# Will this change to a Trainium2 kernel pass its check?

The kernel runs 3 model parts in a row (tinyllama, hgrn, minicpm2) on the 8 cores of one Trainium2 chip. It is written with Tile and Bass and kept as a source tree under src/, which a build step joins into one file. The check builds it, runs it in the instruction-level simulator with the race detector on, and compares the outputs with a reference. The source before the change passes.

## The change

~~~diff
--- a/src/common/consts.py
+++ b/src/common/consts.py
@@ -9,7 +9,7 @@
     Buf("ones_col", (P, 1), BF16, "start", "end"),
     Buf("minus_half", (P, 1), F32, "start", "end"),
     Buf("ones_rows", (8, P), F32, "start", "end"),
-    Buf("vec_rows", (P, P), BF16, "start", "t_qkv"),
+    Buf("vec_rows", (P, P), BF16, "start", "t_mix"),
     Buf("vecs", (P, P), F32, "start", "end"),
 ]
 class Consts:
@@ -35,9 +35,9 @@
     def __init__(self, kit):
         self.kit, self.rows, self.cols, self.used, self.at = kit, kit.take("vec_rows"), kit.take("vecs"), 0, {}
         kit.nc.vector.memset(self.rows[:], 0.0)
-    def add(self, name, src, n, width=P, own=False):
+    def add(self, name, src, n, width=P):
         self.at[name] = self.used
-        self.kit.stream.small(self.rows[self.used : self.used + n, 0:width], src.rearrange("(n w) -> n w", w=width), own)
+        self.kit.stream.small(self.rows[self.used : self.used + n, 0:width], src.rearrange("(n w) -> n w", w=width))
         self.used += n
     def add_copies(self, name, src, copies):
         self.at[name] = self.used
--- a/src/common/kit.py
+++ b/src/common/kit.py
@@ -18,10 +18,11 @@
     vectors: object = None
     kept: dict = field(default_factory=dict)
     def start(self):
-        self.pid = self.nc.gpsimd.partition_id()
         self.consts = Consts(self)
         self.vectors = Vectors(self)
         self.glu_ring = Ring(self.arena, "glu_both", "glu_act")
+    def find_core(self):
+        self.pid = self.nc.sync.partition_id()
     def take(self, name):
         return self.arena.take(name)
     def bank(self, ring, shape, **kw):
--- a/src/common/stream.py
+++ b/src/common/stream.py
@@ -6,28 +6,21 @@
 class Load:
     tile: object
     moves: tuple
-    own: bool = False
 class Stream:
     def __init__(self, tc):
         self.tc, self.nc, self.turn = tc, tc.nc, 0
         self.ring = [tc.alloc_semaphore(f"stream{i}") for i in range(RING)]
     def push(self, loads, after=None):
         for load in loads:
-            if load.own:
+            sem = self.ring[self.turn % RING]
+            self.turn += 1
+            with self.tc.tile_critical(name=f"load{self.turn}", done={(sem, 16 * len(load.moves)): [load.tile[:]]}) as section:
                 for out, src in load.moves:
-                    self.nc.gpsimd.dma_start(out=out, in_=src)
-            else:
-                self._send(load, after)
-    def _send(self, load, after):
-        sem = self.ring[self.turn % RING]
-        self.turn += 1
-        with self.tc.tile_critical(name=f"load{self.turn}", done={(sem, 16 * len(load.moves)): [load.tile[:]]}) as section:
-            for out, src in load.moves:
-                self.nc.sync.dma_start(out=out, in_=src).then_inc(sem, 16)
-        if after is not None:
-            self.tc.add_manual_dep(section, after.ins.name, SYNC, reason="leave the DMA engines to the exchange")
-    def small(self, out, src, own=False):
-        (self.nc.gpsimd if own else self.nc.sync).dma_start(out=out, in_=src)
+                    self.nc.sync.dma_start(out=out, in_=src).then_inc(sem, 16)
+            if after is not None:
+                self.tc.add_manual_dep(section, after.ins.name, SYNC, reason="leave the DMA engines to the exchange")
+    def small(self, out, src):
+        self.nc.sync.dma_start(out=out, in_=src)
 def whole(tile, src):
     return Load(tile, ((tile[:], src),))
 
--- a/src/hgrn/ffn.py
+++ b/src/hgrn/ffn.py
@@ -9,7 +9,7 @@
 def down_loads(kit):
     tile = kit.take("h_w_down.0")
     kit.kept["h_w_down"] = Weights(kit, "h_w_down", CORES * len(HID_TILES), 1, [tile])
-    return [Load(tile, ((tile[:], rows(kit.ins["hgrn_w_mdown"][:, kit.own_clipped(OWN, D)])),), own=True)]
+    return [Load(tile, ((tile[:], rows(kit.ins["hgrn_w_mdown"][:, kit.own_clipped(OWN, D)])),))]
 def gate_up(kit, c):
     gx_all, ss_all = kit.kept["h_feed"][c]
     rstd, hid = kit.take(f"h_rstd{c}"), kit.take(f"h_hid{c}")
--- a/src/hgrn/oproj.py
+++ b/src/hgrn/oproj.py
@@ -8,7 +8,7 @@
 def loads(kit):
     kit.kept["h_w_o"] = w = kit.take("h_w_o")
     src = kit.ins["hgrn_w_o"][:, kit.own_clipped(OWN, D)]
-    return [Load(w, ((w[:], rows(src, CT)),), own=True)]
+    return [Load(w, ((w[:], rows(src, CT)),))]
 def send(kit, c):
     got = kit.boxes.next(c)[0:CT]
     kit.line.gather(got, kit.kept["h_mixT"][c][:])
--- a/src/hgrn/vectors.py
+++ b/src/hgrn/vectors.py
@@ -2,7 +2,7 @@
 def add(kit):
     own = kit.own_clipped(OWN, D)
     for name in ("g_a", "b_o", "g_m"):
-        kit.vectors.add(f"h_{name}", kit.ins[f"hgrn_{name}"][own], 2, own=True)
+        kit.vectors.add(f"h_{name}", kit.ins[f"hgrn_{name}"][own], 2)
     for name in ("b_u", "b_f"):
         kit.vectors.add(f"h_{name}", kit.ins[f"hgrn_{name}"], 2, width=CT)
 
--- a/src/schedule.py
+++ b/src/schedule.py
@@ -45,19 +45,19 @@
     push(t_embed.loads(kit))
     kit.start()
     t_embed.small_loads(kit)
-    push(t_qkv.loads(kit) + t_oproj.loads(kit))
+    push(t_qkv.loads(kit))
+    kit.find_core()
+    push(t_oproj.loads(kit))
+def first_layer(kit):
+    push = kit.stream.push
+    t_embed.run(kit)
+    t_qkv.double_key(kit)
+    t_qkv.run(kit)
+    late = t_ffn.loads(kit)
+    push(late[:6])
     t_vectors.add(kit)
     h_vectors.add(kit)
     m_setup.vectors(kit)
-def first_layer(kit):
-    push = kit.stream.push
-    t_embed.run(kit)
-    t_qkv.run(kit)
-    late = t_ffn.loads(kit)
-    push(late[:6])
-    kit.vectors.finish()
-    h_project.biases(kit)
-    m_setup.matrices(kit)
     t_attention.start(kit)
     t_attention.scores(kit, 0)
     t_attention.scores(kit, 1)
@@ -67,6 +67,9 @@
     t_oproj.send(kit, 0)
     t_attention.mix(kit, 2)
     t_oproj.send(kit, 1)
+    kit.vectors.finish()
+    h_project.biases(kit)
+    m_setup.matrices(kit)
     for c in range(COUNT):
         mark = t_oproj.run(kit, c)
     push(late[6:] + t_ffn.down_loads(kit), after=mark)
--- a/src/tinyllama/oproj.py
+++ b/src/tinyllama/oproj.py
@@ -10,7 +10,7 @@
     kit.kept["t_w_o"] = w = Weights(kit, "t_w_o", KT, 1)
     kit.kept["t_x_own"] = x = kit.take("t_x_own")
     own = kit.ins["tinyllama_x"][:, kit.own(OWN)].rearrange("(j p) f -> p j f", p=HALF)
-    return [Load(x, ((x[:], own),), own=True), *w.loads((0, rows(kit.ins["tinyllama_w_o"])))]
+    return [*w.loads((0, rows(kit.ins["tinyllama_w_o"]))), Load(x, ((x[:], own),))]
 def send(kit, c):
     got = kit.boxes.next(c)
     kit.line.gather(got, kit.kept["t_mixT"][c][:])
--- a/src/tinyllama/plan.py
+++ b/src/tinyllama/plan.py
@@ -3,7 +3,6 @@
 from src.common.chunks import HALF, HALVES, TOKENS, WIDTH
 from src.common.types import BF16, CORES, F32, P
 from src.tinyllama.config import D, E, GU_PARTS, HEADS, HID, HID_TILES, KT, OWN, TILES
-QKV = HEADS * E + 3 * E
 PLAN = [
     *[Buf(f"t_x{j}", (P, D), BF16, "start", "start") for j in range(TILES)],
     Buf("norm_junk0", (P, D), BF16, "start", "start"),
@@ -12,7 +11,9 @@
     Buf("t_gain", (P, KT), F32, "start", "start"),
     Buf("t_fac", (P, TILES), F32, "start", "t_qkv"),
     Buf("t_hT", (P, KT, TOKENS), BF16, "start", "t_qkv"),
-    *weights.bufs("t_w_qkv", KT, QKV, 1, "start", "t_qkv"),
+    Buf("t_w_q", (P, KT, HEADS * E), BF16, "start", "t_qkv"),
+    *[Buf(f"t_w_{name}", (P, KT, E), BF16, "start", "t_qkv") for name in "kv"],
+    Buf("t_w_kk", (P, KT, 2 * E), BF16, "start", "t_qkv"),
     Buf("t_cos_tok", (P, TILES, 4, 32), BF16, "start", "t_qkv"),
     Buf("t_sin_tok", (P, TILES, 4, 32), BF16, "start", "t_qkv"),
     *[Buf(f"t_{name}", (P, TOKENS), BF16, "start", "t_qkv") for name in ("cos", "sin")],
--- a/src/tinyllama/qkv.py
+++ b/src/tinyllama/qkv.py
@@ -1,18 +1,21 @@
 from src.common import rope
 from src.common.matmul import accumulate
+from src.common.stream import whole
 from src.common.types import P
-from src.common.weights import Weights
 from src.tinyllama import embed
-from src.tinyllama.config import E, HEADS, KT, TILES
-Q = HEADS * E
+from src.tinyllama.config import E, KT, TILES
 def loads(kit):
-    kit.kept["t_w_qkv"] = w = Weights(kit, "t_w_qkv", KT, 1)
-    q, k, v = (kit.ins[f"tinyllama_w_{name}"].rearrange("(p k) n -> p k n", k=KT) for name in "qkv")
-    return w.loads((0, q), (Q, k), (Q + E, k), (Q + 2 * E, v))
+    kit.kept["t_w_qkv"] = {name: kit.take(f"t_w_{name}") for name in "kqv"}
+    return [whole(w, kit.ins[f"tinyllama_w_{name}"].rearrange("(p k) n -> p k n", k=KT)) for name, w in kit.kept["t_w_qkv"].items()]
+def double_key(kit):
+    once, twice = kit.kept["t_w_qkv"]["k"], kit.take("t_w_kk")
+    for d in range(2):
+        kit.nc.gpsimd.tensor_copy(twice[:, :, d * E : (d + 1) * E], once[:])
+    kit.kept["t_w_qkv"]["k"] = twice
 def run(kit):
     hT, w = kit.kept.pop("t_hT"), kit.kept.pop("t_w_qkv")
     cos, sin = kit.take("t_cos"), kit.take("t_sin")
-    keys = project(kit, hT, w, 2)
+    keys = project(kit, hT, w["k"], 0)
     embed.spread_factors(kit)
     for tok, out in zip(kit.kept.pop("t_tables"), (cos, sin)):
         rope.tables(kit, tok, out)
@@ -21,25 +24,25 @@
     def turn(m, ps, out, factors):
         return rope.turn(kit, ps[:], kit.take(f"t_raw{m}")[:], kit.take(f"t_tmp{m}")[:], cos[:], sin[:], out[:], factors[:])
     rest = turn(2, keys, k, plain)
-    low = project(kit, hT, w, 0)
+    low = project(kit, hT, w["q"], 0)
     rest()
     rest = turn(0, low, q0, scaled)
-    high = project(kit, hT, w, 1)
+    high = project(kit, hT, w["q"], 1)
     rest()
     rest = turn(1, high, q1, scaled)
-    values(kit, hT, w)
+    values(kit, hT, w["v"])
     rest()
     kit.kept["t_kqv"] = (k, (q0, q1), kit.kept.pop("t_v"))
 def project(kit, hT, w, m):
     ps = kit.bank("acc", [P, hT.shape[-1]])
-    accumulate(kit.nc, ps[:], [(w.at(k, m * P, P), hT[:, k, :]) for k in range(KT)])
+    accumulate(kit.nc, ps[:], [(w[:, k, m * P : (m + 1) * P], hT[:, k, :]) for k in range(KT)])
     return ps
 def values(kit, hT, w):
     nc = kit.nc
     v, fac = kit.take("t_v"), kit.kept.pop("t_fac")
     for j in range(TILES):
         ps = kit.bank("acc", [P, E])
-        accumulate(nc, ps[:], [(hT[:, k, j * P : (j + 1) * P], w.at(k, Q + 2 * E, E)) for k in range(KT)])
+        accumulate(nc, ps[:], [(hT[:, k, j * P : (j + 1) * P], w[:, k, :]) for k in range(KT)])
         nc.scalar.mul(v[:, j, :], ps[:], fac[:, j : j + 1])
     kit.kept["t_v"] = v
 
~~~

## Review

The diff moves the partition id from gpsimd to sync, drops the own flag of loads, splits t_w_qkv into separate tiles and delays the vector loads. What does src/schedule.py order before, between and after the moved calls?

~~~text
$ cat -n src/schedule.py | sed -n '1,80p'
1	from src.common import boxes, consts, outputs, steps, workspace
2	from src.common.arena import Arena
3	from src.common.banks import Banks
4	from src.common.chunks import COUNT
5	from src.common.evac import Evac
6	from src.common.exchange import Line
7	from src.common.kit import Kit
8	from src.common.outputs import Outputs
9	from src.common.stream import Stream
10	from src.common.types import PE
11	from src.hgrn import enter as h_enter
12	from src.hgrn import ffn as h_ffn
13	from src.hgrn import oproj as h_oproj
14	from src.hgrn import plan as h_plan
15	from src.hgrn import project as h_project
16	from src.hgrn import vectors as h_vectors
17	from src.minicpm2 import attention as m_attention
18	from src.minicpm2 import cache as m_cache
19	from src.minicpm2 import close as m_close
20	from src.minicpm2 import ffn as m_ffn
21	from src.minicpm2 import oproj as m_oproj
22	from src.minicpm2 import plan as m_plan
23	from src.minicpm2 import qkv as m_qkv
24	from src.minicpm2 import setup as m_setup
25	from src.tinyllama import attention as t_attention
26	from src.tinyllama import embed as t_embed
27	from src.tinyllama import ffn as t_ffn
28	from src.tinyllama import oproj as t_oproj
29	from src.tinyllama import plan as t_plan
30	from src.tinyllama import qkv as t_qkv
31	from src.tinyllama import vectors as t_vectors
32	def run(tc, ins, outs):
33	    plan = [*consts.PLAN, *workspace.PLAN, *boxes.PLAN, *outputs.PLAN, *t_plan.PLAN, *h_plan.PLAN, *m_plan.PLAN]
34	    with tc.sbuf_pool(name="arena", bufs=1) as sbuf, tc.psum_pool(name="banks", bufs=1) as psum:
35	        arena = Arena(sbuf, plan)
36	        mail = boxes.Boxes(arena)
37	        kit = Kit(tc, tc.nc, ins, outs, arena, Banks(psum), Stream(tc), mail, Line(tc, mail.all()))
38	        with tc.manual_schedule(engines={PE}):
39	            first_loads(kit)
40	            first_layer(kit)
41	            second_layer(kit)
42	            third_layer(kit)
43	def first_loads(kit):
44	    push = kit.stream.push
45	    push(t_embed.loads(kit))
46	    kit.start()
47	    t_embed.small_loads(kit)
48	    push(t_qkv.loads(kit) + t_oproj.loads(kit))
49	    t_vectors.add(kit)
50	    h_vectors.add(kit)
51	    m_setup.vectors(kit)
52	def first_layer(kit):
53	    push = kit.stream.push
54	    t_embed.run(kit)
55	    t_qkv.run(kit)
56	    late = t_ffn.loads(kit)
57	    push(late[:6])
58	    kit.vectors.finish()
59	    h_project.biases(kit)
60	    m_setup.matrices(kit)
61	    t_attention.start(kit)
62	    t_attention.scores(kit, 0)
63	    t_attention.scores(kit, 1)
64	    t_attention.mix(kit, 0)
65	    t_attention.scores(kit, 2)
66	    t_attention.mix(kit, 1)
67	    t_oproj.send(kit, 0)
68	    t_attention.mix(kit, 2)
69	    t_oproj.send(kit, 1)
70	    for c in range(COUNT):
71	        mark = t_oproj.run(kit, c)
72	    push(late[6:] + t_ffn.down_loads(kit), after=mark)
73	    wave = t_ffn.gate_up(kit, 0).wave_steps(4)
74	    steps.run(wave[:1])
75	    push(h_project.loads(kit) + h_oproj.loads(kit) + h_ffn.loads(kit))
76	    steps.run(wave[1:])
77	def second_layer(kit):
78	    push = kit.stream.push
79	    ahead = t_ffn.gate_up(kit, 1)
80	    ahead.block()
~~~

The schedule runs t_embed.loads, kit.start, small_loads, then the weights; the manual schedule that opens at line 38 lists the PE engine alone. Which lines use kit.pid, own slices, or gpsimd, sync and scalar queues across src/?

~~~text
$ grep -rnE 'pid|\.own\(|own_clipped|partition_id|own=True|dma_start|manual_schedule' src
src/minicpm2/close.py:15:    nc.sync.dma_start(out=kit.outs[2][:, :], in_=tok[:])
src/schedule.py:38:        with tc.manual_schedule(engines={PE}):
src/common/kit.py:21:        self.pid = self.nc.gpsimd.partition_id()
src/common/kit.py:30:        return bass.ds(self.pid * width, width)
src/common/kit.py:31:    def own_clipped(self, width, total):
src/common/kit.py:32:        return bass.ds(smin(self.pid * width, total - width), width)
src/common/outputs.py:21:        self.kit.nc.sync.dma_start(out=out[lo : lo + HALF, :].rearrange("p (r f) -> p r f", r=owners), in_=got[:, 0:owners, :])
src/common/stream.py:18:                    self.nc.gpsimd.dma_start(out=out, in_=src)
src/common/stream.py:26:                self.nc.sync.dma_start(out=out, in_=src).then_inc(sem, 16)
src/common/stream.py:30:        (self.nc.gpsimd if own else self.nc.sync).dma_start(out=out, in_=src)
src/tinyllama/oproj.py:12:    own = kit.ins["tinyllama_x"][:, kit.own(OWN)].rearrange("(j p) f -> p j f", p=HALF)
src/tinyllama/oproj.py:13:    return [Load(x, ((x[:], own),), own=True), *w.loads((0, rows(kit.ins["tinyllama_w_o"])))]
src/hgrn/vectors.py:3:    own = kit.own_clipped(OWN, D)
src/hgrn/vectors.py:5:        kit.vectors.add(f"h_{name}", kit.ins[f"hgrn_{name}"][own], 2, own=True)
src/hgrn/ffn.py:12:    return [Load(tile, ((tile[:], rows(kit.ins["hgrn_w_mdown"][:, kit.own_clipped(OWN, D)])),), own=True)]
src/hgrn/oproj.py:10:    src = kit.ins["hgrn_w_o"][:, kit.own_clipped(OWN, D)]
src/hgrn/oproj.py:11:    return [Load(w, ((w[:], rows(src, CT)),), own=True)]
~~~

What does the arena allot for buffers by phase, and how does it choose addresses?

~~~text
$ cat -n src/common/arena.py | sed -n '1,80p'
1	from dataclasses import dataclass
2	from concourse import mybir
3	from src.common.chunks import COUNT
4	from src.common.epochs import INDEX
5	ALIGN = 64
6	LIMIT = 207 * 1024
7	SMALL = 1024
8	@dataclass(frozen=True)
9	class Buf:
10	    name: str
11	    shape: tuple
12	    dtype: object
13	    born: str
14	    dies: str
15	    @property
16	    def bytes(self):
17	        n = mybir.dt.size(self.dtype)
18	        for extent in self.shape[1:]:
19	            n *= extent
20	        return -(-n // ALIGN) * ALIGN
21	    def meets(self, other):
22	        return INDEX[self.born] <= INDEX[other.dies] and INDEX[other.born] <= INDEX[self.dies]
23	def each(name, shape, dtype, born, dies):
24	    return [Buf(f"{name}{c}", shape, dtype, born, dies) for c in range(COUNT)]
25	def fit(order):
26	    at, top, placed = {}, 0, []
27	    for b in order:
28	        spot = 0
29	        for lo, hi in sorted((at[p.name], at[p.name] + p.bytes) for p in placed if p.meets(b)):
30	            if spot + b.bytes <= lo:
31	                break
32	            spot = max(spot, hi)
33	        at[b.name] = spot
34	        top = max(top, spot + b.bytes)
35	        placed.append(b)
36	    return at, top
37	def pack(bufs, rounds=600):
38	    order = sorted(bufs, key=lambda b: (b.bytes < SMALL, INDEX[b.born] - INDEX[b.dies], -b.bytes))
39	    large = sum(b.bytes >= SMALL for b in bufs)
40	    at, top = fit(order)
41	    seed = 1
42	    for _ in range(rounds):
43	        if top <= LIMIT:
44	            break
45	        seed = (seed * 1103515245 + 12345) % 2**31
46	        i, j = seed // 7 % large, seed // 7919 % large
47	        trial = list(order)
48	        trial.insert(j, trial.pop(i))
49	        found = fit(trial)
50	        if found[1] <= top:
51	            order, (at, top) = trial, found
52	    assert top <= LIMIT, f"the plan needs {top} bytes a partition"
53	    return at
54	class Arena:
55	    def __init__(self, pool, bufs):
56	        self.pool, self.bufs, self.at = pool, {b.name: b for b in bufs}, pack(bufs)
57	        assert len(self.bufs) == len(bufs), "two buffers of one name"
58	    def take(self, name):
59	        b = self.bufs.pop(name)
60	        return self.pool.tile(list(b.shape), b.dtype, name=name, offset=self.at[name])
61	    def again(self, name):
62	        b = self.bufs[name]
63	        return self.pool.tile(list(b.shape), b.dtype, name=name, offset=self.at[name])
64	    def take_chunks(self, name, count):
65	        return [self.take(f"{name}{i}") for i in range(count)]
~~~

The arena lets tiles share bytes when their INDEX ranges are disjoint; the pool gets explicit offsets. How does src/common/epochs.py order the phase names?

~~~text
$ cat -n src/common/epochs.py | sed -n '1,40p'
1	ORDER = (
2	    "start",
3	    "t_qkv",
4	    "t_attend",
5	    "t_mix",
6	    "t_ffn",
7	    "t_ffn1",
8	    "h_project",
9	    "h_mix",
10	    "h_ffn",
11	    "h_close",
12	    "m_qkv",
13	    "m_attend",
14	    "m_mix",
15	    "m_ffn",
16	    "m_close",
17	    "end",
18	)
19	INDEX = {name: i for i, name in enumerate(ORDER)}
~~~

What do the Consts and Vectors classes write, when, and on which engines, from the first memset to finish?

~~~text
$ cat -n src/common/consts.py | sed -n '1,70p'
1	from src.common.types import ALU, BF16, F32, P
2	from src.common.arena import Buf
3	MASKED = -1.0e30
4	PLAN = [
5	    Buf("ident", (P, P), BF16, "start", "end"),
6	    Buf("ident_f32", (P, P), F32, "start", "end"),
7	    Buf("mask", (P, P), BF16, "start", "t_attend"),
8	    Buf("turn", (P, P), BF16, "start", "m_attend"),
9	    Buf("ones_col", (P, 1), BF16, "start", "end"),
10	    Buf("minus_half", (P, 1), F32, "start", "end"),
11	    Buf("ones_rows", (8, P), F32, "start", "end"),
12	    Buf("vec_rows", (P, P), BF16, "start", "t_qkv"),
13	    Buf("vecs", (P, P), F32, "start", "end"),
14	]
15	class Consts:
16	    def __init__(self, kit):
17	        nc = kit.nc
18	        self.ident, self.mask, self.turn = kit.take("ident"), kit.take("mask"), kit.take("turn")
19	        self.ones_col, self.ones_rows = kit.take("ones_col"), kit.take("ones_rows")
20	        self.minus_half = kit.take("minus_half")
21	        nc.vector.memset(self.ones_rows[:], 1.0)
22	        nc.vector.memset(self.minus_half[:], -0.5)
23	        nc.gpsimd.memset(self.ident[:], 0.0)
24	        nc.gpsimd.affine_select(out=self.ident[:], in_=self.ident[:], compare_op=ALU.not_equal, fill=1.0, base=0, pattern=[[-1, P]], channel_multiplier=1)
25	        nc.gpsimd.memset(self.mask[:], 0.0)
26	        nc.gpsimd.affine_select(out=self.mask[:], in_=self.mask[:], compare_op=ALU.is_ge, fill=MASKED, base=0, pattern=[[-1, P]], channel_multiplier=1)
27	        self.ident_f32 = kit.take("ident_f32")
28	        nc.vector.tensor_copy(self.ident_f32[:], self.ident[:])
29	        nc.vector.memset(self.ones_col[:], 1.0)
30	        for half in (0, 64):
31	            lo, hi = slice(half, half + 32), slice(half + 32, half + 64)
32	            nc.vector.tensor_scalar_mul(self.turn[:, lo], self.ident[:, hi], -1.0)
33	            nc.vector.tensor_copy(self.turn[:, hi], self.ident[:, lo])
34	class Vectors:
35	    def __init__(self, kit):
36	        self.kit, self.rows, self.cols, self.used, self.at = kit, kit.take("vec_rows"), kit.take("vecs"), 0, {}
37	        kit.nc.vector.memset(self.rows[:], 0.0)
38	    def add(self, name, src, n, width=P, own=False):
39	        self.at[name] = self.used
40	        self.kit.stream.small(self.rows[self.used : self.used + n, 0:width], src.rearrange("(n w) -> n w", w=width), own)
41	        self.used += n
42	    def add_copies(self, name, src, copies):
43	        self.at[name] = self.used
44	        w = src.shape[-1]
45	        for i in range(copies):
46	            self.kit.stream.small(self.rows[self.used : self.used + 1, i * w : (i + 1) * w], src[:, :])
47	        self.used += 1
48	    def finish(self):
49	        ps = self.kit.bank("tr", [P, P], dtype=BF16)
50	        self.kit.nc.tensor.transpose(ps[:], self.rows[:], self.kit.consts.ident[:])
51	        self.kit.nc.vector.tensor_copy(self.cols[:], ps[:])
52	    def col(self, name, i=0, p=P):
53	        c = self.at[name] + i
54	        return self.cols[0:p, c : c + 1]
55	    def cols_of(self, name, n):
56	        c = self.at[name]
57	        return self.cols[:, c : c + n]
~~~

The hazards are the bytes of vec_rows to t_mix against tiles taken before finish, the sync queue blocked ahead of the moved vector loads while PE waits in finish, gpsimd casts lost on sync, and a stale kit.pid. Which births do the remaining tinyllama Bufs carry?

~~~text
$ cat -n src/tinyllama/plan.py | sed -n '1,60p'
1	from src.common import weights
2	from src.common.arena import Buf, each
3	from src.common.chunks import HALF, HALVES, TOKENS, WIDTH
4	from src.common.types import BF16, CORES, F32, P
5	from src.tinyllama.config import D, E, GU_PARTS, HEADS, HID, HID_TILES, KT, OWN, TILES
6	QKV = HEADS * E + 3 * E
7	PLAN = [
8	    *[Buf(f"t_x{j}", (P, D), BF16, "start", "start") for j in range(TILES)],
9	    Buf("norm_junk0", (P, D), BF16, "start", "start"),
10	    Buf("norm_junk1", (P, D), BF16, "start", "start"),
11	    Buf("t_gain_raw", (P, KT), BF16, "start", "start"),
12	    Buf("t_gain", (P, KT), F32, "start", "start"),
13	    Buf("t_fac", (P, TILES), F32, "start", "t_qkv"),
14	    Buf("t_hT", (P, KT, TOKENS), BF16, "start", "t_qkv"),
15	    *weights.bufs("t_w_qkv", KT, QKV, 1, "start", "t_qkv"),
16	    Buf("t_cos_tok", (P, TILES, 4, 32), BF16, "start", "t_qkv"),
17	    Buf("t_sin_tok", (P, TILES, 4, 32), BF16, "start", "t_qkv"),
18	    *[Buf(f"t_{name}", (P, TOKENS), BF16, "start", "t_qkv") for name in ("cos", "sin")],
19	    *[Buf(f"t_rstd_{name}", (P, TOKENS), F32, "t_qkv", "t_qkv") for name in "kq"],
20	    *[Buf(f"t_raw{m}", (P, TOKENS), BF16, "t_qkv", "t_qkv") for m in range(3)],
21	    *[Buf(f"t_tmp{m}", (P, TOKENS), BF16, "t_qkv", "t_qkv") for m in range(3)],
22	    *[Buf(name, (P, TOKENS), BF16, "t_qkv", "t_attend") for name in ("t_q0", "t_q1", "t_k")],
23	    Buf("t_v", (P, TILES, E), BF16, "t_qkv", "t_attend"),
24	    *[Buf(f"t_p{j}", (P, HEADS, (j + 1) * P), BF16, "t_attend", "t_attend") for j in range(TILES)],
25	    *[Buf(f"t_pT{j}", (P, j + 1, HEADS, P), BF16, "t_attend", "t_attend") for j in range(TILES)],
26	    *[Buf(f"t_{name}{j}", (P, HEADS), F32, "t_attend", "t_attend") for j in range(TILES) for name in ("top", "sum")],
27	    *each("t_mixT", (P, 2, WIDTH), BF16, "t_attend", "t_mix"),
28	    *weights.bufs("t_w_o", KT, OWN, 1, "start", "t_mix"),
29	    Buf("t_x_own", (HALF, TOKENS // HALF, OWN), BF16, "start", "t_mix"),
30	    *each("t_x1", (P, 2, WIDTH), F32, "t_mix", "h_project"),
31	    *each("t_sq", (P, 2, WIDTH), BF16, "t_mix", "t_mix"),
32	    *each("t_gx", (P, 2, WIDTH), BF16, "t_mix", "t_ffn"),
33	    *each("t_ss", (1, WIDTH), F32, "t_mix", "t_ffn"),
34	    *each("t_rstd_col", (HALF, HALVES), F32, "t_ffn", "t_ffn1"),
35	    *each("t_rstd", (P, WIDTH), F32, "t_ffn", "t_ffn1"),
36	    *weights.bufs("t_w_gate", KT, HID, GU_PARTS, "start", "t_ffn1"),
37	    *weights.bufs("t_w_up", KT, HID, GU_PARTS, "start", "t_ffn1"),
38	    *weights.bufs("t_w_down", CORES * len(HID_TILES), OWN, 2, "start", "h_project"),
39	    *each("t_hid", (P, len(HID_TILES), WIDTH), BF16, "t_ffn", "h_project"),
40	    *each("t_y", (P, 2, WIDTH), BF16, "t_ffn", "m_close"),
41	]
~~~

Which tiles does t_ffn.loads take before late[:6] is pushed?

~~~text
$ cat -n src/tinyllama/ffn.py | sed -n '1,60p'
1	from src.common import glu, norms
2	from src.common.stream import Load
3	from src.common.types import CORES, P
4	from src.common.weights import Weights, rows, zipped
5	from src.tinyllama.config import D, GU_PARTS, HID_TILES, KT
6	def loads(kit):
7	    kit.kept["t_w_gu"] = pair = [Weights(kit, f"t_w_{name}", KT, GU_PARTS) for name in ("gate", "up")]
8	    return zipped(*[w.loads((0, rows(kit.ins[f"tinyllama_w_{name}"]))) for w, name in zip(pair, ("gate", "up"))])
9	def down_loads(kit):
10	    kit.kept["t_w_down"] = w = Weights(kit, "t_w_down", CORES * len(HID_TILES), 2)
11	    src = kit.ins["tinyllama_w_down"].rearrange("(r n) f -> n r f", r=CORES)
12	    out = []
13	    for part, tile in enumerate(w.tiles):
14	        by_core = tile[:].rearrange("p (r i) f -> p r i f", i=len(HID_TILES))
15	        cores = slice(part * CORES // 2, (part + 1) * CORES // 2)
16	        out.append(Load(tile, tuple((by_core[0:m, :, i, :], src[lo : lo + m, cores]) for i, (lo, m) in enumerate(HID_TILES))))
17	    return out
18	def gate_up(kit, c):
19	    gx_all, ss_all = kit.kept["t_feed"][c]
20	    rstd, hid = kit.take(f"t_rstd{c}"), kit.take(f"t_hid{c}")
21	    last, m = len(HID_TILES) - 1, HID_TILES[-1][1]
22	    kit.nc.gpsimd.memset(hid[m:P, last, :], 0.0)
23	    factors = norms.Factors(kit, ss_all, kit.take(f"t_rstd_col{c}"), rstd, D)
24	    feed = [(2 * r + j, P, gx_all[:, r, j, :]) for r in range(CORES) for j in range(2)]
25	    return glu.GateUp(kit, feed, kit.kept["t_w_gu"], HID_TILES, factors, hid, box(kit))
26	def box(kit):
27	    return kit.boxes.hidden(0, len(HID_TILES))
28	def down(kit, c):
29	    y = kit.take(f"t_y{c}")
30	    kit.kept.setdefault("t_y", []).append(y)
31	    return glu.Down(kit, box(kit), kit.kept["t_w_down"], HID_TILES, kit.kept["t_x1"][c][:], y[:]).steps()
~~~

What do loads, send and run take, and what does run read besides t_x_own?

~~~text
$ cat -n src/tinyllama/oproj.py | sed -n '1,50p'
1	from src.common import norms
2	from src.common.chunks import HALF, HALVES
3	from src.common.exchange import ROWS
4	from src.common.matmul import accumulate, add_transposed
5	from src.common.stream import Load
6	from src.common.types import ACT, CORES, P
7	from src.common.weights import Weights, rows
8	from src.tinyllama.config import KT, OWN
9	def loads(kit):
10	    kit.kept["t_w_o"] = w = Weights(kit, "t_w_o", KT, 1)
11	    kit.kept["t_x_own"] = x = kit.take("t_x_own")
12	    own = kit.ins["tinyllama_x"][:, kit.own(OWN)].rearrange("(j p) f -> p j f", p=HALF)
13	    return [Load(x, ((x[:], own),), own=True), *w.loads((0, rows(kit.ins["tinyllama_w_o"])))]
14	def send(kit, c):
15	    got = kit.boxes.next(c)
16	    kit.line.gather(got, kit.kept["t_mixT"][c][:])
17	    kit.kept.setdefault("t_mix_all", []).append(got)
18	def run(kit, c):
19	    w, x_own, mix = kit.kept["t_w_o"], kit.kept["t_x_own"], kit.kept["t_mix_all"][c]
20	    nc = kit.nc
21	    t = mix.shape[-1]
22	    ps = kit.bank("acc", [P, 2, t])
23	    for j in range(2):
24	        cols = slice(j * P, (j + 1) * P)
25	        first = accumulate(nc, ps[:, j, :], [(w.at(2 * r + i, j * P, P), mix[:, r, i, :]) for r in range(CORES) for i in range(2)], last=False)
26	        add_transposed(nc, ps[:, j, :], [(x_own[:, c * HALVES + i, cols], i * HALF, (i + 1) * HALF) for i in range(HALVES)], kit.consts.ident)
27	    x1, sq, gx, ss = (kit.take(f"t_{name}{c}") for name in ("x1", "sq", "gx", "ss"))
28	    nc.scalar.copy(x1[:], ps[:])
29	    nc.scalar.activation(sq[:], ps[:], ACT.Square)
30	    for j in range(2):
31	        nc.vector.tensor_scalar_mul(gx[:, j, :], ps[:, j, :], kit.vectors.col("t_g_m", j))
32	    gx_all, ss_all = kit.boxes.next(c), kit.boxes.next_row(c)
33	    kit.line.gather(gx_all, gx[:])
34	    norms.square_sums(kit, [sq[:, j, :] for j in range(2)], ss[:])
35	    kit.line.gather(ss_all, ss[:], ROWS)
36	    kit.kept.setdefault("t_x1", []).append(x1)
37	    kit.kept.setdefault("t_feed", []).append((gx_all, ss_all))
38	    return first
~~~

Of the lines that read vector columns, the earlier lines showed src/tinyllama/oproj.py:31. Where in src/ do col, cols_of, cols and at of kit.vectors appear, and is any ahead of the moved finish?

~~~text
$ grep -rnE 'vectors\.|t_w_qkv|m_mats|h_half_bias|QKV' src
src/minicpm2/setup.py:5:        kit.vectors.add(f"m_{name}", kit.ins[f"minicpm2_{name}"], KT)
src/minicpm2/setup.py:7:        kit.vectors.add_copies(f"m_{name}", kit.ins[f"minicpm2_{name}"], 4)
src/minicpm2/setup.py:11:    nc.vector.tensor_scalar_mul(rot[:], ident[:], kit.vectors.col("m_cos"))
src/minicpm2/setup.py:12:    nc.vector.scalar_tensor_tensor(rot[:], kit.consts.turn[:], kit.vectors.col("m_sin"), rot[:], ALU.mult, ALU.add)
src/minicpm2/setup.py:15:    kit.kept["m_mats"] = (rot, pick, spread)
src/minicpm2/plan.py:6:QKV = G * 2 * E + 2 * E + E
src/minicpm2/plan.py:12:    Buf("m_w_qkv", (P, KT, QKV), BF16, "h_ffn", "m_qkv"),
src/minicpm2/ffn.py:25:    nc.vector.tensor_mul(gx[:], x1[:], kit.vectors.cols_of("m_g_m", KT).unsqueeze(2).to_broadcast([P, KT, B]))
src/minicpm2/qkv.py:29:    rot = kit.kept["m_mats"][0]
src/minicpm2/qkv.py:34:    nc.vector.tensor_mul(xg[:], x, kit.vectors.cols_of("m_g_a", KT).unsqueeze(2).to_broadcast([P, KT, B]))
src/minicpm2/qkv.py:63:    nc.tensor.matmul(rep[:], kit.kept["m_mats"][2][:], v_new[:], start=True, stop=True)
src/minicpm2/oproj.py:13:    nc.tensor.matmul(one[:], kit.kept["m_mats"][1][:], kit.kept["m_halves"][:], start=True, stop=True)
src/schedule.py:49:    t_vectors.add(kit)
src/schedule.py:50:    h_vectors.add(kit)
src/schedule.py:58:    kit.vectors.finish()
src/tinyllama/plan.py:6:QKV = HEADS * E + 3 * E
src/tinyllama/plan.py:15:    *weights.bufs("t_w_qkv", KT, QKV, 1, "start", "t_qkv"),
src/tinyllama/vectors.py:2:    kit.vectors.add("t_g_m", kit.ins["tinyllama_g_m"], 2)
src/tinyllama/qkv.py:9:    kit.kept["t_w_qkv"] = w = Weights(kit, "t_w_qkv", KT, 1)
src/tinyllama/qkv.py:13:    hT, w = kit.kept.pop("t_hT"), kit.kept.pop("t_w_qkv")
src/tinyllama/oproj.py:31:        nc.vector.tensor_scalar_mul(gx[:, j, :], ps[:, j, :], kit.vectors.col("t_g_m", j))
src/hgrn/project.py:10:    half = kit.take("h_half_bias")
src/hgrn/project.py:11:    c = kit.vectors.at["h_b_f"]
src/hgrn/project.py:12:    kit.nc.vector.tensor_scalar(half[:], kit.vectors.cols[0:CT, c : c + 2], SHIFT, 0.5, ALU.add, ALU.mult)
src/hgrn/project.py:13:    kit.kept["h_half_bias"] = half
src/hgrn/project.py:40:    nc.scalar.activation(keep[:, 0], pre[:, 2, :], ACT.Tanh, bias=kit.kept["h_half_bias"][:, m : m + 1], scale=0.5)
src/hgrn/project.py:43:    nc.vector.scalar_tensor_tensor(feed[:, 0], pre[:, 1, :], kit.vectors.col("h_b_u", m, CT), lose[:, 0], ALU.add, ALU.mult)
src/hgrn/plan.py:13:    Buf("h_half_bias", (CT, 2), F32, "start", "h_mix"),
src/hgrn/vectors.py:5:        kit.vectors.add(f"h_{name}", kit.ins[f"hgrn_{name}"][own], 2, own=True)
src/hgrn/vectors.py:7:        kit.vectors.add(f"h_{name}", kit.ins[f"hgrn_{name}"], 2, width=CT)
src/hgrn/enter.py:10:        nc.vector.tensor_scalar_mul(gy[:, j, :], y[:, j, :], kit.vectors.col("h_g_a", j))
src/hgrn/oproj.py:25:        nc.vector.scalar_tensor_tensor(x1[:, j, :], ps[:, j, :], kit.vectors.col("h_b_o", j), y[:, j, :], ALU.add, ALU.add)
src/hgrn/oproj.py:26:        nc.vector.tensor_scalar_mul(gx[:, j, :], x1[:, j, :], kit.vectors.col("h_g_m", j))
~~~

Those lines closed two hazards: the late weight tiles are born at start, so no older tile lies under them, and no vector column is read before the moved finish. The arena sum is still open. What are E, HEADS, KT, GU_PARTS and the other sizes in tinyllama's config?

~~~text
$ grep -rnE . src/tinyllama/config.py
1:from src.common.types import ALL, PAIRS
2:D = 2048
3:KT = 16
4:HEADS = 4
5:E = 64
6:HID = 704
7:OWN = 256
8:HID_TILES = ((0, 128), (128, 128), (256, 128), (384, 128), (512, 128), (640, 64))
9:TILES = 3
10:SCALE = 0.125
11:GU_PARTS = 4
12:SHARDS = {
13:    "tinyllama_w_q": (None, ALL),
14:    "tinyllama_w_k": (None, PAIRS),
15:    "tinyllama_w_v": (None, PAIRS),
16:    "tinyllama_w_o": (None, ALL),
17:    "tinyllama_g_m": (ALL,),
18:    "tinyllama_w_gate": (None, ALL),
19:    "tinyllama_w_up": (None, ALL),
20:    "tinyllama_w_down": (None, ALL),
21:}
~~~

The config gives KT 16, HEADS 4, E 64 for the arena sum. Which later Bufs do hgrn and minicpm2 have, and what are RING, WIDTH, TOKENS and HALF?

~~~text
$ grep -rnE '^(RING|WIDTH|TOKENS|HALF|HALVES|COUNT|CORES)\b|(Buf|bufs|each)\(.*"(t_ffn|t_ffn1|t_mix|h_project|h_mix|h_ffn|h_close)", "(h_|m_|end)|(Buf|bufs)\(f?"(h|o|m)_(w|v)|bfloat16|float32' src
src/minicpm2/plan.py:8:    *weights.bufs("m_k_sb", B, POS_TILES * E, CACHE_PARTS, "h_project", "h_ffn"),
src/minicpm2/plan.py:9:    Buf("m_v_sb", (P, B, POS_TILES * E), BF16, "h_ffn", "m_attend"),
src/minicpm2/plan.py:10:    Buf("m_kT", (P, PAIRS, ROW), BF16, "h_mix", "m_attend"),
src/minicpm2/plan.py:11:    Buf("m_w_once", (P, KT, (G + 2) * E), BF16, "h_mix", "h_ffn"),
src/minicpm2/plan.py:12:    Buf("m_w_qkv", (P, KT, QKV), BF16, "h_ffn", "m_qkv"),
src/minicpm2/plan.py:13:    Buf("m_w_o", (E, G, D), BF16, "h_ffn", "m_mix"),
src/minicpm2/plan.py:14:    *weights.bufs("m_w_gate", KT, HID, 1, "h_close", "m_ffn"),
src/minicpm2/plan.py:15:    *weights.bufs("m_w_up", KT, HID, 1, "h_close", "m_ffn"),
src/minicpm2/plan.py:16:    Buf("m_w_down", (P, HID_TILES, D), BF16, "h_close", "m_ffn"),
src/minicpm2/plan.py:20:    Buf("m_qb", (P, (PAIRS + 1) * HEADS), BF16, "h_ffn", "m_attend"),
src/minicpm2/plan.py:27:    Buf("m_v_new", (B, 2, E), BF16, "m_qkv", "m_attend"),
src/minicpm2/plan.py:28:    Buf("m_v_rep", (HEADS, P), BF16, "m_qkv", "m_attend"),
src/minicpm2/plan.py:33:    Buf("m_diag", (HEADS, 2, HEADS), BF16, "h_ffn", "m_attend"),
src/common/outputs.py:4:PLAN = [b for layer in range(2) for b in each(f"y_tok{layer}_", (HALF, HALVES, 2 * P), BF16, "h_close", "m_close")]
src/common/banks.py:7:    def take(self, ring, shape, dtype=mybir.dt.float32):
src/common/stream.py:3:RING = 24
src/common/chunks.py:1:TOKENS = 384
src/common/chunks.py:2:COUNT = 2
src/common/chunks.py:3:WIDTH = TOKENS // COUNT
src/common/chunks.py:4:HALF = 96
src/common/chunks.py:5:HALVES = WIDTH // HALF
src/common/workspace.py:4:RING = 2
src/common/types.py:2:BF16, F32 = mybir.dt.bfloat16, mybir.dt.float32
src/common/types.py:6:CORES = 8
src/tinyllama/plan.py:30:    *each("t_x1", (P, 2, WIDTH), F32, "t_mix", "h_project"),
src/tinyllama/plan.py:39:    *each("t_hid", (P, len(HID_TILES), WIDTH), BF16, "t_ffn", "h_project"),
src/tinyllama/plan.py:40:    *each("t_y", (P, 2, WIDTH), BF16, "t_ffn", "m_close"),
src/hgrn/plan.py:8:    *weights.bufs("h_w_yuf", KT, 3 * CH, 1, "t_attend", "h_mix"),
src/hgrn/plan.py:9:    Buf("h_w_o", (CT, 2 * CORES, OWN), BF16, "t_attend", "h_mix"),
src/hgrn/plan.py:10:    *weights.bufs("h_w_gate", KT, HID, 1, "t_attend", "h_ffn"),
src/hgrn/plan.py:11:    *weights.bufs("h_w_up", KT, HID, 1, "t_attend", "h_ffn"),
src/hgrn/plan.py:12:    *weights.bufs("h_w_down", CORES * len(HID_TILES), OWN, 1, "h_project", "h_close"),
src/hgrn/plan.py:14:    *each("h_gy", (P, 2, WIDTH), BF16, "t_ffn1", "h_mix"),
src/hgrn/plan.py:15:    *each("h_sq0", (P, 2, WIDTH), BF16, "t_ffn1", "h_mix"),
src/hgrn/plan.py:16:    *each("h_ss0", (1, WIDTH), F32, "t_ffn1", "h_mix"),
src/hgrn/plan.py:17:    *each("h_rstd0_col", (HALF, HALVES), F32, "h_project", "h_mix"),
src/hgrn/plan.py:18:    *each("h_rstd0", (P, WIDTH), F32, "h_project", "h_mix"),
src/hgrn/plan.py:19:    *[Buf(f"h_{name}{m}", (CT, 3 if name == "pre" else 1, WIDTH), F32, "h_project", "h_mix") for m in range(2) for name in SCRATCH],
src/hgrn/plan.py:20:    *[b for m in range(2) for b in each(f"h_trail{m}_", (CT, 1, WIDTH), F32, "h_project", "h_mix")],
src/hgrn/plan.py:21:    *each("h_mixT", (CT, 2, WIDTH), BF16, "h_project", "h_mix"),
(48 lines in all)
~~~

A partition id held on the sync engine is likely harmless but not closed. The number of small hgrn buffers after line 21 of its plan, and src/common/banks.py beyond its line 7, also stayed unread. Does the changed kernel pass the check?

## Verdict

1. The change moves own-slice loads from gpsimd to sync, where those that are pushed now use the ring of 24 (the hgrn vectors go through small, without it), splits t_w_qkv with a gpsimd key copy, and moves vector loads and finish later.
2. Bytes: vec_rows now dies at t_mix. finish stands before t_oproj.run, which takes the t_mix tiles (oproj.py line 27). The h weights born at t_attend share none of its bytes; h_w_down, born at h_project, may.
3. Memory: q, k, v and kk take 8192 + 2048 + 2048 + 4096 = 16384 bytes a partition, against 16 * 448 * 2 = 14336 before. That is 2048 more, in start and t_qkv alone; LIMIT is 211968. The search likely still fits.
4. Values: kk holds k twice, as columns Q to Q + 2E did; project reads columns 0 to 127 of kk, and q and v keep their order.
5. Sync queue, the heaviest risk: PE waits in finish for vector loads behind late[:6]. Those tiles are born at start, so no earlier tile lies under them, and the loads that wait for mark are pushed later. No cycle appears.
6. Uses of pid follow find_core; vector columns are read after finish.
7. Open: the tr bank ring, input types on sync, and the SP register across sections. Each is likely harmless.

Forecast: passes.

## The check

~~~text
tile_stack_tinyllama_hgrn_minicpm2.py: 46 modules, 1443 lines
Relative error of output 0 in the simulator: 4.725e-03
Relative error of output 1 in the simulator: 6.318e-03
Relative error of output 2 in the simulator: 6.105e-03
1 passed
~~~

## What the pass rests on

The changed kernel passed, with relative errors from 4.725e-03 to 6.318e-03. Its safety may rest most on vec_rows dying at t_mix, because finish reads it after attention takes its tiles. How does the library treat a pool tile placed by offset= over one still in use?

~~~text
$ grep -rnE 'offset=|waiting for tile slot|overlap.*tile|released? (early|when|after)' docs/trainium-docs/programming-models/02-tile.md
(library or docs, not printed)
~~~

Which lines of the stub tile_rust.pyi describe offset placement of tiles and what releases them?

~~~text
$ grep -rnE 'offset: int|offset=|tile slot|releas' lib/concourse/tile_rust.pyi
(library or docs, not printed)
~~~

Which hgrn buffers follow line 21 of its plan?

~~~text
$ cat -n src/hgrn/plan.py | sed -n '1,45p'
1	from src.common import weights
2	from src.common.arena import Buf, each
3	from src.common.chunks import HALF, HALVES, WIDTH
4	from src.common.types import BF16, CORES, F32, P
5	from src.hgrn.config import CH, CT, D, HID, HID_TILES, KT, OWN
6	SCRATCH = ("pre", "side", "keep", "lose", "feed")
7	PLAN = [
8	    *weights.bufs("h_w_yuf", KT, 3 * CH, 1, "t_attend", "h_mix"),
9	    Buf("h_w_o", (CT, 2 * CORES, OWN), BF16, "t_attend", "h_mix"),
10	    *weights.bufs("h_w_gate", KT, HID, 1, "t_attend", "h_ffn"),
11	    *weights.bufs("h_w_up", KT, HID, 1, "t_attend", "h_ffn"),
12	    *weights.bufs("h_w_down", CORES * len(HID_TILES), OWN, 1, "h_project", "h_close"),
13	    Buf("h_half_bias", (CT, 2), F32, "start", "h_mix"),
14	    *each("h_gy", (P, 2, WIDTH), BF16, "t_ffn1", "h_mix"),
15	    *each("h_sq0", (P, 2, WIDTH), BF16, "t_ffn1", "h_mix"),
16	    *each("h_ss0", (1, WIDTH), F32, "t_ffn1", "h_mix"),
17	    *each("h_rstd0_col", (HALF, HALVES), F32, "h_project", "h_mix"),
18	    *each("h_rstd0", (P, WIDTH), F32, "h_project", "h_mix"),
19	    *[Buf(f"h_{name}{m}", (CT, 3 if name == "pre" else 1, WIDTH), F32, "h_project", "h_mix") for m in range(2) for name in SCRATCH],
20	    *[b for m in range(2) for b in each(f"h_trail{m}_", (CT, 1, WIDTH), F32, "h_project", "h_mix")],
21	    *each("h_mixT", (CT, 2, WIDTH), BF16, "h_project", "h_mix"),
22	    *each("h_x1", (P, 2, WIDTH), F32, "h_mix", "h_close"),
23	    *each("h_sq", (P, 2, WIDTH), BF16, "h_mix", "h_ffn"),
24	    *each("h_gx", (P, 2, WIDTH), BF16, "h_mix", "h_ffn"),
25	    *each("h_ss", (1, WIDTH), F32, "h_mix", "h_ffn"),
26	    *each("h_rstd_col", (HALF, HALVES), F32, "h_ffn", "h_ffn"),
27	    *each("h_rstd", (P, WIDTH), F32, "h_ffn", "h_ffn"),
28	    *each("h_hid", (P, len(HID_TILES), WIDTH), BF16, "h_ffn", "h_close"),
29	    *each("h_y", (P, 2, WIDTH), BF16, "h_ffn", "m_close"),
30	]
~~~

By line 48 of 02-tile.md, when a tile placed with offset= lies on bytes that other tiles were written to before it, its first write waits until those tiles have been used for the last time; the stub settled nothing. The hgrn plan's large buffers before h_project are h_w_yuf, h_w_o, h_w_gate and h_w_up. Does an earlier death of vec_rows put it under an attention tile and close a cycle?

The death of vec_rows at t_mix keeps attention's tiles off its bytes until finish has read it. With t_qkv, first fit may place it under t_p or t_pT tiles, likely t_pT2, which live in t_attend alone. mix(2) writes t_pT2 and PE reads it before finish in the manual order. The first write of t_pT2 waits for the last use of vec_rows, the transpose in finish, which stands behind mix(2) on PE. The kernel should fail at the build, as a deadlock in Tile's scheduler over a tile slot.

~~~diff
--- a/src/common/consts.py
+++ b/src/common/consts.py
@@ -9,7 +9,7 @@
     Buf("ones_col", (P, 1), BF16, "start", "end"),
     Buf("minus_half", (P, 1), F32, "start", "end"),
     Buf("ones_rows", (8, P), F32, "start", "end"),
-    Buf("vec_rows", (P, P), BF16, "start", "t_mix"),
+    Buf("vec_rows", (P, P), BF16, "start", "t_qkv"),
     Buf("vecs", (P, P), F32, "start", "end"),
 ]
 class Consts:
~~~

The build should fail with a deadlock: Tile's scheduler should report waiting for a tile slot, likely of t_pT2, held by vec_rows until the transpose in finish, and no core should run.

~~~text
tile_stack_tinyllama_hgrn_minicpm2.py: 46 modules, 1443 lines
E   concourse.bass_interp.DeadlockException: Deadlock detected!
E   Tile h_w_down.0_1426 (needed by I-3148, InstRemoteWaitInc from src/common/stream.py:17) is waiting for a slot of tag 'offset=123392 bytes=16384 bufs=1 align_bytes=32' of pool 'arena' (bufs=1); live tiles on the bytes of that tag's free slots: t_w_gate.0_434, t_w_gate.1_435, t_w_gate.2_436.
E   Tile m_k_sb.1_1428 (needed by I-3158, InstRemoteWaitInc from src/common/stream.py:17) is waiting for a slot of tag 'offset=172800 bytes=3840 bufs=1 align_bytes=32' of pool 'arena' (bufs=1); live tiles on the bytes of that tag's free slots: t_w_o.0_179.
E   Tile m_qb_1923 (needed by I-1924, InstMemset from src/minicpm2/setup.py:19) is waiting for a slot of tag 'offset=116288 bytes=1888 bufs=1 align_bytes=32' of pool 'arena' (bufs=1); live tiles on the bytes of that tag's free slots: h_w_o_865.
E   Tile m_diag_1925 (needed by I-1926, InstMemset from src/minicpm2/setup.py:19) is waiting for a slot of tag 'offset=122816 bytes=288 bufs=1 align_bytes=32' of pool 'arena' (bufs=1); live tiles on the bytes of that tag's free slots: h_w_o_865.
E   Tile m_w_gate.0_2417 (needed by I-3188, InstRemoteWaitInc from src/common/stream.py:17) is waiting for a slot of tag 'offset=84032 bytes=11520 bufs=1 align_bytes=32' of pool 'arena' (bufs=1); live tiles on the bytes of that tag's free slots: h_w_gate.0_866, h_w_up.0_867.
E   Tile m_w_o_2416 (needed by I-3183, InstRemoteWaitInc from src/common/stream.py:17) is waiting for a slot of tag 'offset=107072 bytes=9216 bufs=1 align_bytes=32' of pool 'arena' (bufs=1); live tiles on the bytes of that tag's free slots: h_w_o_865, h_w_yuf.0_864.
E   Tile m_w_up.0_2418 (needed by I-3193, InstRemoteWaitInc from src/common/stream.py:17) is waiting for a slot of tag 'offset=95552 bytes=11520 bufs=1 align_bytes=32' of pool 'arena' (bufs=1); live tiles on the bytes of that tag's free slots: h_w_up.0_867, h_w_yuf.0_864.
E   Tile t_pT2_620 (needed by I-625, InstTensorCopy from src/common/evac.py:8) is waiting for a slot of tag 'offset=181760 bytes=3072 bufs=1 align_bytes=32' of pool 'arena' (bufs=1); live tiles on the bytes of that tag's free slots: vec_rows_153.
E   Tile tr45_631 (needed by I-632, InstMatmult from src/tinyllama/attention.py:28) is waiting for a slot of tag 'offset=14336 bytes=2048 bufs=1 align_bytes=32' of pool 'banks' (bufs=1); all of that tag's slots are held by tr43_621.
E   Tile m_w_once_1431 (needed by I-3173, InstRemoteWaitInc from src/common/stream.py:17) is waiting for a slot of tag 'offset=189440 bytes=7680 bufs=1 align_bytes=32' of pool 'arena' (bufs=1); live tiles on the bytes of that tag's free slots: t_hid0_798, t_hid1_1067, t_mixT1_483, t_v_374.
E   If the tiles on a line above must be live at the same time, raise bufs= for their tag or give some of them another tag.
E   If tiles on the same bytes must be live at the same time, give one of them other bytes, for example with offset= or a larger ring window.
Core 0 deadlocked waiting for tile slot h_w_down.0_1426 (space=SB, bytes=2097152, tag=Some("offset=123392 bytes=16384 bufs=1 align_bytes=32_arena_95")) in I-3148
Core 0 deadlocked waiting for tile slot m_k_sb.1_1428 (space=SB, bytes=491520, tag=Some("offset=172800 bytes=3840 bufs=1 align_bytes=32_arena_95")) in I-3158
Core 0 deadlocked waiting for tile slot m_qb_1923 (space=SB, bytes=241664, tag=Some("offset=116288 bytes=1888 bufs=1 align_bytes=32_arena_95")) in I-1924
Core 0 deadlocked waiting for tile slot m_diag_1925 (space=SB, bytes=36864, tag=Some("offset=122816 bytes=288 bufs=1 align_bytes=32_arena_95")) in I-1926
Core 0 deadlocked waiting for tile slot m_w_gate.0_2417 (space=SB, bytes=1474560, tag=Some("offset=84032 bytes=11520 bufs=1 align_bytes=32_arena_95")) in I-3188
Core 0 deadlocked waiting for tile slot m_w_o_2416 (space=SB, bytes=1179648, tag=Some("offset=107072 bytes=9216 bufs=1 align_bytes=32_arena_95")) in I-3183
Core 0 deadlocked waiting for tile slot m_w_up.0_2418 (space=SB, bytes=1474560, tag=Some("offset=95552 bytes=11520 bufs=1 align_bytes=32_arena_95")) in I-3193
Core 0 deadlocked waiting for tile slot t_pT2_620 (space=SB, bytes=393216, tag=Some("offset=181760 bytes=3072 bufs=1 align_bytes=32_arena_95")) in I-625
Core 0 deadlocked waiting for tile slot tr45_631 (space=PSUM, bytes=262144, tag=Some("offset=14336 bytes=2048 bufs=1 align_bytes=32_banks_98")) in I-632
Core 0 deadlocked waiting for tile slot t_pT2_620 (space=SB, bytes=393216, tag=Some("offset=181760 bytes=3072 bufs=1 align_bytes=32_arena_95")) in I-630
Core 0 deadlocked waiting for tile slot m_w_once_1431 (space=SB, bytes=983040, tag=Some("offset=189440 bytes=7680 bufs=1 align_bytes=32_arena_95")) in I-3173
(cores stuck: [0]; every core's waits and its program are in check.log)
1 failed
~~~

## Why

In `src/common/consts.py` the change lets `vec_rows` die at `t_mix` instead of `t_qkv`; in `src/schedule.py` it moves `finish`, whose PE transpose reads that tile, behind `mix(2)`. The arena then keeps tiles of `t_attend` off its bytes. With `t_qkv` put back alone, the build deadlocked: `t_pT2_620` waited for bytes where `vec_rows_153` was live, and the matmult of attention.py:28 for `tr45_631`, whose slot `tr43_621` held. By 02-tile.md, when a tile placed with `offset=` lies on bytes that other tiles were written to before it, its first write waits until their last use is over; here that use stood behind `mix(2)` in PE's manual order. The runs do not isolate the sync loads or the key copy. Across these builds, a planned life of `vec_rows` that reached its last read held, before the change and after it, and one that ended before attention while the read stood behind `mix(2)` failed.

Read before the verdict: src/schedule.py:1-80, src/common/arena.py:1-80, src/common/epochs.py:1-40, src/common/consts.py:1-70, src/tinyllama/plan.py:1-60, src/tinyllama/ffn.py:1-60, src/tinyllama/oproj.py:1-50.
